# Will this change to a Trainium2 kernel pass its check?

The kernel runs 3 model parts in a row (pe, gru, lumina) on the 8 cores of one Trainium2 chip. It is written with Tile and Bass and kept as a source tree under src/, which a build step joins into one file. The check builds it, runs it in the instruction-level simulator with the race detector on, and compares the outputs with a reference. The source before the change passes.

## The change

~~~diff
--- a/src/common/banks.py
+++ b/src/common/banks.py
@@ -10,7 +10,6 @@
     ("max_first", (1, 2, 3, 4), "att", "att", ("max",)),
     ("score", (3, 4, 5), "att", "att", ("max_first",)),
     ("out", (6, 7), "att", "att", ()),
-    ("mod", (5, 7), "att", "att", ("score", "out")),
     ("own", (1, 2), "att", "att", ("max", "max_first")),
     ("wo0", (0,), "att", "att", ("max",)),
     ("norm0", (1, 2), "att", "att", ("max", "max_first", "own")),
--- a/src/lumina/mod.py
+++ b/src/lumina/mod.py
@@ -1,8 +1,7 @@
-from src.common import banks, vectors
+from src.common import vectors
 from src.common.names import ACT, P
 from src.lumina.config import GAIN_A, GAIN_M, KC, SHIFT_A, SHIFT_M
-BANKS = banks.of("mod")
-THIRD = 384
+AT = 400
 def vector(k, which, c=0, count=1):
     at = KC * which + c
     return k.sb.l_mod[:, :, :].rearrange("p r j -> p (r j)")[:, at : at + count]
@@ -15,30 +14,21 @@
     k.pool.chain(nc.gpsimd.tensor_mul(sb.l_c0[:, :], sb.l_th[:, :], cond))
     k.pool.chain(nc.gpsimd.tensor_add(sb.l_c0[:, :], sb.l_c0[:, :], cond))
     return k.pool.mark(nc.gpsimd.tensor_scalar_mul(sb.l_silu[:, :], sb.l_c0[:, :], 0.5))
-def rows(k, silu, marks, half):
-    nc, sb, n, part = k.nc, k.sb, THIRD, len(marks)
+def columns(k, silu, blocks, bank):
+    nc, sb = k.nc, k.sb
     k.pe.after(k.pool, silu)
-    if part >= 2:
-        k.pe.after(k.act, marks[part - 2])
     for i in range(3):
         k.stream.wait(k.pe, f"l_mod{i}")
-    ps = sb.bank(BANKS[part % 2])[:, 0:n]
-    for c in range(KC // 2 * half, KC // 2 * (half + 1)):
-        j, lhs = c % 4, sb.l_silu[:, c : c + 1].broadcast_to([P, 32])
-        rhs = sb.l_w_mod[:, c, part * n : (part + 1) * n]
-        inst = nc.tensor.matmul(ps[32 * j : 32 * j + 32], lhsT=lhs, rhs=rhs, start=c < 4, stop=c >= KC - 4, skip_group_check=True)
-    if half:
-        k.act.after(k.pe, k.pe.mark(inst))
-        marks.append(k.act.mark(nc.scalar.copy(sb.l_mrow[:, part * n : (part + 1) * n], ps)))
-def columns(k, mark):
-    nc, sb = k.nc, k.sb
-    k.pe.after(k.act, mark)
-    for j in range(9):
-        inst = nc.tensor.matmul(sb.bank(BANKS[1])[:, j : j + 1], lhsT=sb.l_mrow[:, j * P : (j + 1) * P], rhs=sb.k_32th[:, :], start=True, stop=True)
+    for j in blocks:
+        for c in range(KC):
+            out, w = sb.bank(bank)[:, AT + j : AT + j + 1], sb.l_w_mod[:, c, j * P : (j + 1) * P]
+            inst = nc.tensor.matmul(out, lhsT=w, rhs=sb.l_silu[:, c : c + 1], start=(c == 0), stop=(c == KC - 1), skip_group_check=True)
     return k.pe.mark(inst)
-def keep(k, mark):
+def keep(k, blocks, bank, mark):
+    cols, n = slice(blocks.start, blocks.stop), len(blocks)
     k.dve.after(k.pe, mark)
-    return k.dve.mark(k.nc.vector.tensor_add(k.sb.l_modown[:, :], k.sb.bank(BANKS[1])[:, 0:9], vectors.col(k, "lumina_b_mod", 0, 9)))
+    ps = k.sb.bank(bank)[:, AT + blocks.start : AT + blocks.stop]
+    return k.dve.mark(k.nc.vector.tensor_add(k.sb.l_modown[:, cols], ps, vectors.col(k, "lumina_b_mod", blocks.start, n)))
 def send(k, read, past):
     for line, m in (*past, (k.dve, read)):
         k.pool.after(line, m)
--- a/src/lumina/plan.py
+++ b/src/lumina/plan.py
@@ -11,7 +11,6 @@
     ("l_w_up", W0 + 59904, (P, 12, 512), BF, "gru", "l_ff"),
     ("l_w_down", W0 + 72192, (P, 4, 1536), BF, "gru", "l_down"),
     ("l_silu", 3264, (P, 12), BF, "start", "wo"),
-    ("l_mrow", A0 + 52736, (P, 1152), BF, "att", "att"),
     ("l_modown", 3296, (P, 9), F32, "start", "gru"),
     ("l_mod", 3360, (P, 8, 9), F32, "start", "end"),
     ("l_g1", 3648, (P, 12), F32, "start", "end"),
--- a/src/pe/attention.py
+++ b/src/pe/attention.py
@@ -58,14 +58,17 @@
 def outputs(k, job):
     tiles = CHUNKS[job[0]][3] // P
     return k.sb.bank(BANKS_OUT[job[1]])[:, 0 : tiles * EACH].rearrange("p (t e) -> p t e", e=EACH)
+def hold(k, s, job):
+    j, h = job
+    k.pe.after(k.dve, s.divided.get((j - 1, h)))
+    for pair in s.kept.get(j - 1, ()) if h == 1 else ():
+        k.pe.after(*pair)
 def value(k, s, job, t, tiles):
     sb, (j, h) = k.sb, job
     n = CHUNKS[j][3]
     probs, out = (sb.pe_PT0, sb.pe_PT1)[h], outputs(k, job)
     if t == 0:
-        k.pe.after(k.dve, s.divided.get((j - 1, h)))
-        for pair in s.kept.get(j - 1, ()) if h == 1 else ():
-            k.pe.after(*pair)
+        hold(k, s, job)
     for u in range(t, t + tiles):
         inst = softmax.weigh_unit(k, out, sb.pe_va[:, u, h, 0:EACH], probs[:, u, 0:n], s.scored[job, t], u == 0, u == TILES - 1)
     s.weighed[j, h, t + tiles - 1] = k.pe.mark(inst)
@@ -106,7 +109,7 @@
     k.pe.after(k.pool, p.blank)
     k.pe.after(k.act, n.copied[TILES - 1])
     return State(k)
-def run(k, p, s, after_maxes, read):
+def run(k, p, s, after_maxes, ahead, behind):
     for i in (1, 2):
         p.turns[i, 1].hold(k.pe)
     for which in range(2):
@@ -120,12 +123,15 @@
         maxes.pop(0)()
         call()
     k.pe.after(*s.wide_first.read[s.wide_first.count - 1])
-    k.pe.after(k.dve, read[0])
     beside = len(maxes)
     for i in range(len(units) + 2 + TURN):
         for call in later[i]:
             call()
         if i < len(units):
+            job = units[i][0]
+            if i and job not in (units[i - 1][0], JOBS[-1]):
+                hold(k, s, job)
+                ahead(JOBS.index(job), BANKS_OUT[job[1]])
             score(k, s, *units[i])
         if i in p.late:
             p.late[i]()
@@ -140,6 +146,8 @@
             k.pe.after(k.dve, p.values[2])
             value(k, s, job, t, tiles)
             if t + tiles == TILES:
+                if job not in (JOBS[0], JOBS[-1]):
+                    later[i + DIVIDE].append(lambda job=job: behind(JOBS.index(job), BANKS_OUT[job[1]], s.weighed[*job, TILES - 1]))
                 later[i + DIVIDE].append(lambda job=job: divide(k, s, job))
                 if job[1] == 1:
                     later[i + TURN] += [lambda j=job[0]: turn(k, s, j), lambda j=job[0]: keep(k, s, j)]
--- a/src/pe/first.py
+++ b/src/pe/first.py
@@ -1,8 +1,9 @@
 from src.common import banks, rope, vectors
+from src.common.warm import warm
 from src.lumina import mod
 from src.pe import attention, norm, project
 from src.pe.config import CHUNKS, TILES, by_block
-IDLE = {0: 6, 1: 4}
+IDLE = {0: 6, 1: 4, 2: 3, 3: 3}
 def blank(k, i):
     sb, j, h = k.sb, i // 2 % 2, i % 2
     cols = slice(640 * j, 640 * j + 640)
@@ -80,6 +81,8 @@
     f.gain()
     f.turn(3)
     f.bias()
+    f.value_bias()
+    warm(k, project.BANK_SPARE, 3)
     f.stats(4)
     f.columns()
     f.stats(5)
@@ -91,7 +94,6 @@
     f.product(0, 1)
     f.turn(4)
     f.product(0, 0)
-    f.value_bias()
     f.scale(5)
     f.turn(5)
     f.table(0)
--- a/src/pe/layer.py
+++ b/src/pe/layer.py
@@ -41,7 +41,7 @@
         k.pool.after(k.dve, projected.turns[2, 0].raw)
         k.sp.after(k.pool, k.pool.mark(nc.gpsimd.memset(sb.pe_xo[:, 1], 0.0)))
         load.own_rows(k, loads.own)
-        k.stream.each(down, 3, 2, [(k.pe, k.mod)])
+        k.stream.each(down[2:], 3, 2)
     projected.late[2] = load_behind_projections
     def after_maxes():
         own.append(output.Own(k, loads.own, s.wide.read[s.wide.count - 1]))
@@ -49,16 +49,15 @@
         own.append(t)
         products = [lambda m=m: t.products(range(m, m + 2), free) for m in range(0, 8, 2)]
         return [*own[0].calls(), *products, lambda: t.residual(own[0].mark)]
-    def columns():
-        k.mod = mod.columns(k, rows[-1])
-        read.append(mod.keep(k, k.mod))
-    rows, product = [], projected.beside[6]
-    for i in range(6):
-        projected.beside[i] = lambda i=i: mod.rows(k, projected.silu, rows, i % 2)
-    projected.beside[6] = lambda: (product(), columns())
-    attention.run(k, projected, s, after_maxes, read)
-    (own, first_tokens), read = own, read[0]
+    blocks = lambda n: range(2 * n - 2, 9 if n == 4 else 2 * n)
+    def columns(n, bank):
+        k.mod = mod.columns(k, projected.silu, blocks(n), bank)
+    def keep(n, bank, mark):
+        read.append(mod.keep(k, blocks(n), bank, mark))
+    attention.run(k, projected, s, after_maxes, columns, keep)
+    (own, first_tokens), read = own, read[-1]
     k.x.off(k.sp, "mix2")
+    k.stream.each(down[:2], 2, 2, [(k.pe, k.mod)])
     k.stream.each(down_last, 2, 8)
     h2, parts = output.run(k, s, own.mark, first_tokens, lambda i, ready: mlp.first_part(k, i, ready), lambda mark, cols: mlp.move_residual(k, mark, cols))
     mod.send(k, read, [h2])
--- a/src/pe/plan.py
+++ b/src/pe/plan.py
@@ -38,8 +38,8 @@
     ("pe_x2", A0, (P, 8, 160), F32, "up", "l_wo"),
     ("pe_c0", A0 + 21728, (P, 8, FIRST), F32, "att", "wo"),
     ("pe_x2b0", A0 + 27328, (P, 8, FIRST), BF, "att", "att"),
-    ("pe_sq0", A0 + 42080, (P, 8, FIRST), BF, "att", "wo"),
-    ("pe_h2a", A0 + 43104, (P, 8, FIRST), BF, "att", "wo"),
+    ("pe_sq0", A0 + 48640, (P, 8, FIRST), BF, "att", "wo"),
+    ("pe_h2a", W_QKV + 5120, (P, 8, FIRST), BF, "att", "wo"),
     ("pe_rs0", A0 + 52224, (P, 2, FIRST), F32, "att", "wo"),
     ("pe_x2b", A0 + 5120, (P, 8, 96), BF, "wo", "wo"),
     ("pe_c", A0 + 7680, (P, 8, 64), F32, "wo", "wo"),
~~~

## Review

The diff moves pe_sq0 and pe_h2a in src/pe/plan.py, drops l_mrow, reorders streams of down and moves value_bias. The first question, from the src/pe/plan.py hunk: where do A0 and W_QKV lie, and which tiles of that plan share bytes with the two new places while they live?

~~~text
$ cat -n src/pe/plan.py | sed -n '1,75p'
1	from src.common.names import BF, F32, P
2	from src.pe.config import FIRST
3	W_QKV, W_O, W_UP, W_DN, A0 = 4096, 10240, 26624, 92160, 157696
4	X_TILES = W_DN + 45056
5	DN_COLS = 6 * P
6	ROWS = (
7	    ("w_qkv", W_QKV, (P, 3, 8, P), BF, "start", "qkv"),
8	    ("w_qkvg", W_DN + 27648, (P, 3, 8, P), BF, "start", "qkv"),
9	    ("w_o", W_O, (P, 8, 1024), BF, "start", "wo"),
10	    ("w_up", W_UP, (P, 8, 8, 512), BF, "start", "up"),
11	    ("w_dn_last", W_DN, (P, 32, 2 * P), BF, "att", "l_wo"),
12	    ("w_dn", W_DN + 16384, (P, 32, DN_COLS), BF, "att", "down"),
13	    ("pe_x", X_TILES, (P, 10, 1024), BF, "start", "qkv"),
14	    ("pe_hT", A0, (P, 8, 1280), BF, "start", "qkv"),
15	    ("pe_hn", W_DN + 33792, (P, 4, 1024), BF, "start", "qkv"),
16	    ("pe_qb", A0 + 20736, (P, 2, 2, 512), BF, "start", "qkv"),
17	    ("pe_t1", A0 + 26624, (P, 2, 512), BF, "start", "qkv"),
18	    ("pe_t2", W_DN + 41984, (P, 2, 512), BF, "start", "qkv"),
19	    ("pe_cvb", A0 + 28672, (P, P), F32, "start", "qkv"),
20	    ("pe_qa", A0 + 29184, (P, 2, 1280), BF, "start", "att"),
21	    ("pe_ka", A0 + 34304, (P, 2, 1280), BF, "start", "att"),
22	    ("pe_va", A0 + 39424, (P, 10, 2, 66), BF, "start", "att"),
23	    ("pe_cosT", A0 + 44544, (P, 1280), BF, "start", "qkv"),
24	    ("pe_sinT", A0 + 47104, (P, 1280), BF, "start", "qkv"),
25	    ("pe_mixall", A0 + 49664, (P, 8, 160), BF, "start", "wo"),
26	    ("v_bqkv", A0 + 53504, (1, 3, P), BF, "start", "qkv"),
27	    ("pe_angn", A0 + 52224, (P, 2, 10, 32), BF, "start", "qkv"),
28	    ("pe_angx", A0 + 42080, (P, 8, 2, 32, 2), BF, "start", "qkv"),
29	    ("pe_PT0", A0, (P, 10, 512), BF, "att", "att"),
30	    ("pe_PT1", A0 + 10240, (P, 10, 512), BF, "att", "att"),
31	    ("pe_m2", A0 + 20480, (P, 2, 4, 2), F32, "att", "att"),
32	    ("pe_m1", A0 + 20608, (P, 2, 4), BF, "att", "att"),
33	    ("pe_mixt", A0 + 20672, (P, 4, P), BF, "att", "att"),
34	    ("pe_rl", A0 + 21696, (P, 2, 4), F32, "att", "att"),
35	    ("pe_mix", A0 + 24768, (P, 8, 160), BF, "att", "wo"),
36	    ("pe_xo", A0 + 44544, (P, 2, 1024), BF, "att", "att"),
37	    ("pe_x2e", W_QKV, (P, 8, 160), F32, "att", "up"),
38	    ("pe_x2", A0, (P, 8, 160), F32, "up", "l_wo"),
39	    ("pe_c0", A0 + 21728, (P, 8, FIRST), F32, "att", "wo"),
40	    ("pe_x2b0", A0 + 27328, (P, 8, FIRST), BF, "att", "att"),
41	    ("pe_sq0", A0 + 42080, (P, 8, FIRST), BF, "att", "wo"),
42	    ("pe_h2a", A0 + 43104, (P, 8, FIRST), BF, "att", "wo"),
43	    ("pe_rs0", A0 + 52224, (P, 2, FIRST), F32, "att", "wo"),
44	    ("pe_x2b", A0 + 5120, (P, 8, 96), BF, "wo", "wo"),
45	    ("pe_c", A0 + 7680, (P, 8, 64), F32, "wo", "wo"),
46	    ("pe_cb", A0 + 11776, (P, 8, 32), F32, "wo", "wo"),
47	    ("pe_sq", A0 + 12800, (P, 8, 96), BF, "wo", "wo"),
48	    ("pe_h2", A0 + 15360, (P, 8, 96), BF, "wo", "up"),
49	    ("pe_rstd", A0 + 17920, (P, 2, 96), F32, "wo", "wo"),
50	    ("pe_hid", A0 + 29184, (P, 32, 160), BF, "wo", "l_wo"),
51	    ("pe_y0", A0 + 19200, (P, 8, 160), BF, "down", "l_wo"),
52	    ("pe_y0n", A0 + 21760, (P, 2, 1024), BF, "down", "l_wo"),
53	)
~~~

In src/pe/plan.py pe_x2e ends at W_QKV+5120 and w_o starts at 10240 (W_QKV+6144), so pe_h2a sits between if it takes 1024 bytes as its old spacing implies; pe_sq0 sits between the end of pe_xo (A0+48640) and pe_mixall (A0+49664). Next, from the src/lumina/plan.py hunk: which lumina tiles overlap those bytes, and which phases do they span?

~~~text
$ cat -n src/lumina/plan.py | sed -n '1,50p'
1	from src.common.names import BF, F32, P
2	from src.pe.plan import A0, W_DN
3	W0 = 68608
4	V0 = 4096
5	L0, L1 = A0, A0 + 29184 + 18048
6	ROWS = (
7	    ("l_w_qkv", W0, (P, 12, 576), BF, "down", "l_qkv"),
8	    ("l_w_o", W0 + 13824, (P, 2, 1536), BF, "down", "l_wo"),
9	    ("l_w_mod", W_DN, (P, 12, 1152), BF, "start", "qkv"),
10	    ("l_w_gate", W0 + 47616, (P, 12, 512), BF, "gru", "l_ff"),
11	    ("l_w_up", W0 + 59904, (P, 12, 512), BF, "gru", "l_ff"),
12	    ("l_w_down", W0 + 72192, (P, 4, 1536), BF, "gru", "l_down"),
13	    ("l_silu", 3264, (P, 12), BF, "start", "wo"),
14	    ("l_mrow", A0 + 52736, (P, 1152), BF, "att", "att"),
15	    ("l_modown", 3296, (P, 9), F32, "start", "gru"),
16	    ("l_mod", 3360, (P, 8, 9), F32, "start", "end"),
17	    ("l_g1", 3648, (P, 12), F32, "start", "end"),
18	    ("l_g2", 3712, (P, 12), F32, "start", "end"),
19	    ("l_th", 3776, (P, 12), F32, "start", "gru"),
20	    ("l_c0", 3872, (P, 12), F32, "start", "gru"),
21	    ("l_nT", L0 + 25856, (P, 6, 32), BF, "l_in", "l_in"),
22	    ("l_cx", L0 + 26240, (P, 6, 32), F32, "l_in", "l_in"),
23	    ("l_sqx", L0 + 27008, (P, 6, 32), BF, "l_in", "l_in"),
24	    ("l_rx", L0 + 27392, (P, 2, 32), F32, "l_in", "l_in"),
25	    ("l_nall", L0 + 7680, (P, 8, 6, 32), BF, "up", "l_qkv"),
26	    ("l_sh", 3936, (P, 12), BF, "start", "end"),
27	    ("l_brow", W0 + 22272, (P, 576), BF, "gru", "l_qkv"),
28	    ("l_f0", L0 + 5120, (P, 576), F32, "gru", "l_in"),
29	    ("l_f1", L0 + 10752, (P, 576), F32, "gru", "l_in"),
30	    ("l_f2", L0 + 13056, (P, 576), F32, "gru", "l_in"),
31	    ("l_f3", L0 + 15360, (P, 576), F32, "gru", "l_in"),
32	    ("l_f4", L0 + 52480, (P, 576), F32, "gru", "l_in"),
33	    ("l_f5", W0 + 19968, (P, 576), F32, "gru", "l_in"),
34	    ("l_xT", L1, (P, 12, 32), BF, "l_in", "l_wo"),
35	    ("l_angx", W0 + 84480, (P, 8, 2, 32, 2), BF, "gru", "l_in"),
36	    ("l_angn", L0 + 7424, (P, 2, 2, 32), BF, "up", "l_in"),
37	    ("l_cosT", W0 + 86784, (P, 256), BF, "gru", "l_qkv"),
38	    ("l_sinT", W0 + 87296, (P, 256), BF, "gru", "l_qkv"),
39	    ("l_recv", V0, (P, 8, 384), BF, "l_in", "l_down"),
40	    ("l_h2all", V0 + 6144, (P, 8, 12, 32), BF, "l_in", "l_ff"),
41	    ("l_sq", V0 + 18432, (P, 3, 256), BF, "l_qkv", "l_qkv"),
42	    ("l_rs", V0 + 19968, (P, 3, 256), F32, "l_qkv", "l_qkv"),
43	    ("l_ln", V0 + 23040, (P, 3, 256), F32, "l_qkv", "l_qkv"),
44	    ("l_qg", V0 + 26112, (P, 3, 256), BF, "l_qkv", "l_qkv"),
45	    ("l_t1", V0 + 27648, (P, 3, 256), BF, "l_qkv", "l_qkv"),
46	    ("l_t2", V0 + 29184, (P, 3, 256), BF, "l_qkv", "l_qkv"),
47	    ("l_qa", W_DN + 19456, (P, 3, 256), BF, "gru", "l_att"),
48	    ("l_ka", W_DN + 20992, (P, 3, 256), BF, "gru", "l_att"),
49	    ("l_va", W_DN + 22528, (P, 2, 3, 128), BF, "gru", "l_att"),
50	    ("l_PT", V0 + 35328, (P, 3, 2, 256), BF, "l_att", "l_att"),
~~~

The lumina plan puts none of its listed rows up to l_PT with phase att on those bytes, but l_w_mod is at W_DN with 12x1152 BF columns (27648 bytes), so it ends at W_DN+27648: it covers all 16384 bytes of w_dn_last and overlaps w_dn (W_DN+16384). From the src/pe/layer.py hunk: which part of down loads into which columns, on which queue, and what waits for the reads of l_w_mod?

~~~text
$ cat -n src/pe/layer.py | sed -n '1,80p'
1	from src.common import consts, tables, vectors
2	from src.common.lines import Batch
3	from src.gru import layer as gru_layer
4	from src.lumina import layer as lumina_layer
5	from src.lumina import load as lumina_load
6	from src.lumina import mod
7	from src.pe import attention, first, load, mlp, output
8	from src.pe.config import TILES
9	class Loads:
10	    def __init__(self, k):
11	        tc = k.tc
12	        self.early, self.late, self.consts, self.qkv = (Batch(tc, n) for n in ("early", "late", "consts", "qkv"))
13	        self.angles, self.own = (Batch(tc, "angles"), Batch(tc, "angles_rest")), Batch(tc, "own")
14	        self.x = [Batch(tc, f"x{t}") for t in range(TILES)]
15	def start(k):
16	    loads = Loads(k)
17	    first, rest = loads.angles
18	    behind = {4: lambda: vectors.load_early(k, loads.early), 5: lambda: load.angles(k, first, slice(0, 4))}
19	    load.x_and_weights(k, loads.x, loads.qkv, behind)
20	    consts.load(k, loads.consts)
21	    tables.use(k, tables.GATES)
22	    load.angles(k, rest, slice(4, TILES))
23	    k.pid = k.nc.partition_id()
24	    for key, out, in_ in lumina_load.mod_weights(k):
25	        k.stream.push(key, out, in_)
26	    vectors.load_late(k, loads.late)
27	    return loads
28	def run(k):
29	    nc, sb = k.nc, k.sb
30	    loads = start(k)
31	    loads.x[TILES - 1].done(k.sp)
32	    down, down_last = load.down_weights(k)
33	    for key, out, in_ in (*load.output_weights(k), *load.up_weights(k)):
34	        k.stream.push(key, out, in_)
35	    projected, s = first.run(k, loads)
36	    own, read = [], []
37	    def load_behind_projections():
38	        k.sp.after(k.pe, projected.last)
39	        k.sp.after(k.pe, projected.turns[2, 0].turned)
40	        k.sp.after(k.dve, projected.turns[2, 0].raw)
41	        k.pool.after(k.dve, projected.turns[2, 0].raw)
42	        k.sp.after(k.pool, k.pool.mark(nc.gpsimd.memset(sb.pe_xo[:, 1], 0.0)))
43	        load.own_rows(k, loads.own)
44	        k.stream.each(down, 3, 2, [(k.pe, k.mod)])
45	    projected.late[2] = load_behind_projections
46	    def after_maxes():
47	        own.append(output.Own(k, loads.own, s.wide.read[s.wide.count - 1]))
48	        t, free = output.Tokens(k, 0, k.dve), [s.narrow.read[s.narrow.count - 1]]
49	        own.append(t)
50	        products = [lambda m=m: t.products(range(m, m + 2), free) for m in range(0, 8, 2)]
51	        return [*own[0].calls(), *products, lambda: t.residual(own[0].mark)]
52	    def columns():
53	        k.mod = mod.columns(k, rows[-1])
54	        read.append(mod.keep(k, k.mod))
55	    rows, product = [], projected.beside[6]
56	    for i in range(6):
57	        projected.beside[i] = lambda i=i: mod.rows(k, projected.silu, rows, i % 2)
58	    projected.beside[6] = lambda: (product(), columns())
59	    attention.run(k, projected, s, after_maxes, read)
60	    (own, first_tokens), read = own, read[0]
61	    k.x.off(k.sp, "mix2")
62	    k.stream.each(down_last, 2, 8)
63	    h2, parts = output.run(k, s, own.mark, first_tokens, lambda i, ready: mlp.first_part(k, i, ready), lambda mark, cols: mlp.move_residual(k, mark, cols))
64	    mod.send(k, read, [h2])
65	    act = mlp.up(k, h2, parts)
66	    tables.use(k, tables.GATES)
67	    for line in (k.act, k.dve):
68	        k.x.departed(line, k.x.so_far())
69	        k.x.off(line, "mix2")
70	    gru_layer.prefetch(k, lumina_load.projection_weights(k))
71	    lumina_layer.prefetch_early(k)
72	    k.gains = mod.gains(k)
73	    entry = gru_layer.Entry(k, gru_layer.small_loads(k, [(k.pe, k.up_done[0])]))
74	    angles = lumina_layer.Angles(k)
75	    y = mlp.down(k, act, entry.chunk)
76	    return y, entry, angles
~~~

Layer.py line 44 loaded all of down with a wait on (k.pe, k.mod); the change loads down[2:] without that wait and down[:2] after attention behind k.mod, then down_last at line 62. Open hazards: column ranges of down[2:] against l_w_mod, key order on the stream, and readers of down. Where in src are down_weights and the stream's each, push and wait defined and used?

~~~text
$ grep -rnE 'down_weights|class Stream|stream\.|w_dn|def each|def push|pe_down|k\.mod\b' src
src/pe/output.py:41:            k.stream.wait(k.pe, f"w_o{i}")
src/pe/layer.py:25:        k.stream.push(key, out, in_)
src/pe/layer.py:32:    down, down_last = load.down_weights(k)
src/pe/layer.py:34:        k.stream.push(key, out, in_)
src/pe/layer.py:44:        k.stream.each(down, 3, 2, [(k.pe, k.mod)])
src/pe/layer.py:53:        k.mod = mod.columns(k, rows[-1])
src/pe/layer.py:54:        read.append(mod.keep(k, k.mod))
src/pe/layer.py:62:    k.stream.each(down_last, 2, 8)
src/pe/mlp.py:12:        k.stream.wait(k.pe, f"w_up{j // 4}")
src/pe/mlp.py:70:                    k.stream.wait(k.pe, f"w_dn{j // 4}")
src/pe/mlp.py:71:            inst = nc.tensor.matmul(ps, lhsT=sb.w_dn[:, j, m * P : (m + 1) * P], rhs=sb.pe_hid[:, j], start=(j == 0), stop=(j == HC - 1))
src/pe/mlp.py:83:            k.stream.wait(k.pe, "w_dn_last")
src/pe/mlp.py:87:            inst = k.nc.tensor.matmul(self.ps, lhsT=k.sb.w_dn_last[:, j, self.cols], rhs=k.sb.pe_hid[:, j], start=(j == 0), stop=(j == HC - 1), skip_group_check=True)
src/pe/plan.py:11:    ("w_dn_last", W_DN, (P, 32, 2 * P), BF, "att", "l_wo"),
src/pe/plan.py:12:    ("w_dn", W_DN + 16384, (P, 32, DN_COLS), BF, "att", "down"),
src/pe/load.py:27:def down_weights(k):
src/pe/load.py:30:    out = [(f"w_dn{g}", sb.w_dn[:, j], src[:, j, 0:DN_COLS]) for g, j in enumerate(groups)]
src/pe/load.py:31:    return out, [("w_dn_last", sb.w_dn_last[:, :, :], src[:, :, DN_COLS:1024])]
src/gru/output.py:18:            k.stream.wait(k.pe, f"g_w_o{i}")
src/gru/layer.py:10:            k.stream.pieces(key, parts, [(k.pe, mark), (k.pool, k.x2_moved), (k.dve, k.x2_read)])
src/gru/steps.py:38:        k.stream.wait(k.pe, f"g_w_back{i}")
src/gru/steps.py:68:        k.stream.wait(k.pe, f"g_w_in{i}")
src/common/stream.py:2:class Stream:
src/common/stream.py:8:    def push(self, key, out, in_, free=(), most=LANES):
src/common/stream.py:21:    def each(self, loads, most, chunks, free=()):
src/lumina/output.py:11:        k.stream.wait(k.pe, f"l_w_o{i}")
src/lumina/layer.py:4:        k.stream.push(key, out, in_, [(k.pe, k.up_done[7])])
src/lumina/layer.py:10:            self.k.stream.pieces(key, pieces, self.free, 4)
src/lumina/layer.py:14:            self.k.stream.pieces(key, pieces, self.free, 4)
src/lumina/mlp.py:13:            k.stream.wait(k.pe, f"{key}{i_half}")
src/lumina/mlp.py:50:    k.stream.wait(k.pe, "l_down")
src/lumina/plan.py:75:MIDDLE_USE = ("k_mats", "k_eps", "v_cols", "w_dn_last", "pe_hid", "pe_x2", "pe_y0", "pe_y0n", "g_yT", "g_y1", "l_mod", "l_g2", "l_recv", "l_x2", "l_xT", "l_x2b", "l_c", "l_sq2", "l_rstd", "l_h2", "l_h2all", "l_rsall", "l_w_gate", "l_w_up", "l_sh2", "l_bgu")
src/lumina/mod.py:24:        k.stream.wait(k.pe, f"l_mod{i}")
src/lumina/fold.py:13:            self.k.stream.wait(line, f"l_qkv{i}")
~~~

src/pe/load.py lines 27-31 key the groups w_dn0 upward and src/pe/mlp.py line 70 waits on w_dn{j // 4}, so two four-row groups of 1536 bytes a row would reach W_DN+28672, past the end of l_w_mod. Next: does src/common/stream.py carry each key's lane and count independently of issue order, and can one load stand in the way of another on its engine?

~~~text
$ cat -n src/common/stream.py | sed -n '1,60p'
1	LANES = 6
2	class Stream:
3	    def __init__(self, tc, sp):
4	        self.sp = sp
5	        self.sems = [tc.alloc_semaphore(f"stream_{i}") for i in range(LANES)]
6	        self.count = 0
7	        self.at = {}
8	    def push(self, key, out, in_, free=(), most=LANES):
9	        i, lane = self.count, self.count % LANES
10	        if i >= most:
11	            self.arrived(self.sp, i - most)
12	        for line, mark in free:
13	            self.sp.after(line, mark)
14	        self.sp.e.dma_start(out=out, in_=in_).then_inc(self.sems[lane], 16)
15	        self.at[key] = i
16	        self.count += 1
17	    def pieces(self, key, parts, free=(), most=LANES):
18	        for i, (out, in_) in enumerate(parts):
19	            self.push((key, i), out, in_, free, most)
20	        self.at[key] = self.count - 1, len(parts)
21	    def each(self, loads, most, chunks, free=()):
22	        for key, out, in_ in loads:
23	            parts = [(out[:, i : i + chunks], in_[:, i : i + chunks]) for i in range(0, out.shape[1], chunks)]
24	            self.pieces(key, parts, free, most)
25	    def wait(self, line, key):
26	        last, count = self.at[key] if isinstance(self.at[key], tuple) else (self.at[key], 1)
27	        for i in range(max(last - count + 1, last - LANES + 1), last + 1):
28	            self.arrived(line, i)
29	    def arrived(self, line, i):
30	        lane, value = i % LANES, 16 * (i // LANES + 1)
31	        name = f"stream_{lane}"
32	        if line.seen.get(name, 0) < value:
33	            line.e.wait_ge(self.sems[lane], value)
34	            line.seen[name] = value
~~~

Still with the question on each and lanes pending from src/common/stream.py, the groups from src/pe/load.py line 27 need their lengths. Which j rows does each group hold, and what does down_weights or own_rows write besides w_dn and pe_xo?

~~~text
$ cat -n src/pe/load.py | sed -n '1,60p'
1	from concourse import bass
2	from src.pe.config import TILES
3	from src.pe.plan import DN_COLS
4	def x_and_weights(k, tiles, weights, behind):
5	    names = iter(enumerate(("pe_w_q", "pe_w_k", "pe_w_v")))
6	    for t in range(TILES):
7	        tiles[t].load(k.nc.sync, k.sb.pe_x[:, t], k.ins["pe_x"][t * 128 : (t + 1) * 128, :])
8	        if t in (2, 3, 4):
9	            i, name = next(names)
10	            weights.load(k.nc.sync, k.sb.w_qkv[:, i], k.ins[name][:, :].rearrange("(p k) n -> p k n", k=8))
11	        behind.get(t, lambda: None)()
12	def angles(k, batch, tiles):
13	    for i, name in enumerate(("pe_cos", "pe_sin")):
14	        batch.load(k.nc.sync, k.sb.pe_angn[:, i, tiles], k.ins[name][:, :].rearrange("(t p) d -> p t d", p=128)[:, tiles])
15	def own_rows(k, batch):
16	    nc, sb = k.nc, k.sb
17	    x = k.ins["pe_x"][:, :].rearrange("(i c b) d -> c i b d", c=8, b=16)
18	    mine = x[bass.ds(k.pid, 1)]
19	    batch.load(nc.sync, sb.pe_xo[:, 0], mine[0:1, 0:8].squeeze(0))
20	    batch.load(nc.sync, sb.pe_xo[0:32, 1], mine[0:1, 8:10].squeeze(0))
21	def output_weights(k):
22	    src = k.ins["pe_w_o"][:, :].rearrange("(k p) n -> p k n", p=128)
23	    return [(f"w_o{i}", k.sb.w_o[:, 4 * i : 4 * i + 4], src[:, 4 * i : 4 * i + 4]) for i in range(2)]
24	def up_weights(k):
25	    src = k.ins["pe_w_up"][:, :].rearrange("(k p) (g n) -> p g k n", p=128, n=512)
26	    return [(f"w_up{g}", k.sb.w_up[:, g], src[:, g]) for g in range(8)]
27	def down_weights(k):
28	    src, sb = k.ins["pe_w_down"][:, :].rearrange("(j p) n -> p j n", p=128), k.sb
29	    groups = [slice(4 * g, 4 * g + 4) for g in range(8)]
30	    out = [(f"w_dn{g}", sb.w_dn[:, j], src[:, j, 0:DN_COLS]) for g, j in enumerate(groups)]
31	    return out, [("w_dn_last", sb.w_dn_last[:, :, :], src[:, :, DN_COLS:1024])]
~~~

Every down group holds four rows of 1536 bytes, so down[2:] starts at W_DN+28672, past l_w_mod's end at W_DN+27648, and down[:2] covers the overlap. Stream lanes follow issue order; push number i waits for piece i-most once i has reached most. Now the new pe_h2a place (9216-10240): src/lumina/plan.py imports A0 and W_DN and has rows at 4096 onward, so which rows elsewhere are placed in low memory or near A0+48640?

~~~text
$ grep -rnE '^[A-Z0-9_, ]+ = .*[0-9]{4}|"(g|k|v|x)_?[a-z0-9_A-Z]*", .*\(.*(BF|F32)|import .*(A0|W_QKV|W_DN)' src
src/pe/config.py:2:TOKENS, WIDTH, HIDDEN = 1280, 1024, 4096
src/pe/config.py:8:CHUNKS = ((0, 4, 0, 512, 64, 0), (4, 4, 512, 512, 64, 64), (8, 2, 1024, 256, 32, 128))
src/pe/plan.py:3:W_QKV, W_O, W_UP, W_DN, A0 = 4096, 10240, 26624, 92160, 157696
src/pe/plan.py:4:X_TILES = W_DN + 45056
src/pe/plan.py:26:    ("v_bqkv", A0 + 53504, (1, 3, P), BF, "start", "qkv"),
src/gru/plan.py:2:from src.pe.plan import A0, W_DN
src/gru/plan.py:3:W0 = 4096
src/gru/plan.py:4:G0 = A0 + 29184 + 10240
src/gru/plan.py:6:    ("g_w_in", W0, (P, 6, 2304), BF, "down", "gru"),
src/gru/plan.py:7:    ("g_w_back", W0 + 27648, (P, 6, 2304), BF, "down", "gru"),
src/gru/plan.py:8:    ("g_w_o", W0 + 55296, (P, 6, 768), BF, "down", "l_wo"),
src/gru/plan.py:9:    ("g_h", G0, (P, 192), F32, "down", "gru"),
src/gru/plan.py:10:    ("g_hs", G0 + 768, (P, 192), F32, "gru", "gru"),
src/gru/plan.py:11:    ("g_hb", G0 + 1536, (P, 192), BF, "down", "gru"),
src/gru/plan.py:12:    ("g_hT", G0 + 1920, (P, 6, 7, 32), BF, "down", "l_wo"),
src/gru/plan.py:13:    ("g_zh", G0 + 4608, (P, 192), F32, "gru", "gru"),
src/gru/plan.py:14:    ("g_nu", G0 + 5376, (P, 192), F32, "gru", "gru"),
src/gru/plan.py:15:    ("g_zhb", G0 + 6144, (P, 192), BF, "gru", "gru"),
src/gru/plan.py:16:    ("g_nub", G0 + 6528, (P, 192), BF, "gru", "gru"),
src/gru/plan.py:17:    ("g_b_in", G0 + 6912, (1, 2304), BF, "down", "gru"),
src/gru/plan.py:18:    ("g_b_o", G0 + 11520, (1, 768), BF, "down", "l_wo"),
src/gru/plan.py:19:    ("g_r", A0 + 25856, (P, 192), F32, "gru", "gru"),
src/gru/plan.py:20:    ("g_z", A0 + 26624, (P, 192), F32, "gru", "gru"),
src/gru/plan.py:21:    ("g_n", A0 + 27392, (P, 192), F32, "gru", "gru"),
src/gru/plan.py:22:    ("g_t", A0 + 28160, (P, 192), F32, "gru", "gru"),
src/gru/plan.py:23:    ("g_y1", W_DN + 16384, (P, 2, 768), BF, "gru", "l_wo"),
src/gru/plan.py:24:    ("g_yT", A0 + 17664, (P, 6, 64), BF, "gru", "l_wo"),
src/common/arena.py:3:FIRST, END = 16512, 229344
src/common/consts.py:5:    ("k_mats", 0, (P, 4, P), BF, "start", "end"),
src/common/consts.py:6:    ("k_minus", 1024, (P, P), BF, "start", "end"),
src/common/consts.py:7:    ("k_neghalf", 3200, (P, 1), F32, "start", "end"),
src/common/consts.py:8:    ("k_eps", 3232, (P, 2), F32, "start", "end"),
src/common/consts.py:9:    ("k_32th", 3968, (P, 1), BF, "start", "end"),
src/common/vectors.py:16:    ("v_rows", 1792, (P, P), BF, "start", "att"),
src/common/vectors.py:17:    ("v_cols", 2048, (P, P), F32, "start", "end"),
src/common/vectors.py:18:    ("v_bols", 2560, (P, 8), F32, "start", "end"),
src/common/vectors.py:19:    ("v_bdls", 2592, (P, 8), F32, "start", "end"),
src/common/vectors.py:20:    ("v_ba", 2624, (P, 8), BF, "start", "end"),
src/common/vectors.py:21:    ("v_ga", 1536, (P, 8), BF, "start", "end"),
src/common/vectors.py:22:    ("v_gaf", 1568, (P, 8), F32, "start", "end"),
(49 lines in all)
~~~

In src/gru/plan.py g_w_in starts at 4096 with 27648 bytes, phase down, so it lies over pe_h2a's new bytes 9216-10240; of the printed gru rows only g_b_in (A0+46336 to A0+50944, from phase down) lies on A0+48640 to A0+49664. The stream grep showed src/gru/layer.py line 10 pushing pieces. Which marks do the g_w_in pieces wait for?

~~~text
$ cat -n src/gru/layer.py | sed -n '1,30p'
1	from src.common import banks, tables
2	from src.common.lines import Batch
3	from src.common.warm import warm
4	from src.gru import load, output, state, steps
5	def prefetch(k, between):
6	    up, first = k.up_done, load.input_weights(k)
7	    between = [(key, [(out, in_)]) for key, out, in_ in between]
8	    for items, mark in ((first[:3], k.wo_done), (first[3:], up[0]), (load.recurrent_weights(k), up[3]), (between, up[7]), (load.output_weights(k), up[7])):
9	        for key, parts in items:
10	            k.stream.pieces(key, parts, [(k.pe, mark), (k.pool, k.x2_moved), (k.dve, k.x2_read)])
11	def small_loads(k, free):
12	    batch = Batch(k.tc, "gru_small")
13	    for line, mark in free:
14	        k.pool.after(line, mark)
15	    load.small(k, batch)
16	    return batch
17	class Entry:
18	    def __init__(self, k, small):
19	        self.k, self.g, self.small, self.blank = k, steps.Steps(), small, state.blank(k)
20	    def chunk(self, c, mark):
21	        if c == 0:
22	            state.first(self.k, self.g, self.small, self.blank)
23	        self.last = mark
24	def run(k, entry, start, fold, angles):
25	    g, late = entry.g, output.Output(k, 2, 1, banks.of("late"))
26	    def seed():
27	        k.pe.after(k.act, fold.rows)
28	        warm(k, banks.of("warm_gru"), 2)
29	        late.seed()
30	    def beside(parts):
~~~

The g_w_in waits are pending from src/gru/layer.py; the other side is who touches pe_h2a and pe_sq0. The grep over src named src/pe/output.py line 41, and layer.py line 63 calls output.run with mlp.first_part. Which engines in src/pe/output.py write and read the two moved tiles, and behind which marks?

~~~text
$ cat -n src/pe/output.py | sed -n '20,99p'
20	            k.dve.after(k.pe, k.pe.mark(inst))
21	            k.dve.after(k.pool, k.cols)
22	            rows = slice(4 * half, 4 * half + 4)
23	            bias = sb.v_bols[:, rows].unsqueeze(2).broadcast_to([P, 4, OWN])
24	            self.mark = k.dve.mark(nc.vector.tensor_tensor(out=sb.pe_x2e[:, rows], in0=ps, in1=bias, op=ALU.add))
25	class Tokens:
26	    def __init__(self, k, j, line):
27	        sb, (_, _, _, _, n, at) = k.sb, CHUNKS[j]
28	        self.k, self.j, self.line, self.cols = k, j, line, slice(at, at + n)
29	        self.bank = sb.bank(banks.of(f"wo{j}"))[:, 0 : KC * n].rearrange("p (m t) -> p m t", t=n)
30	        self.x = sb.pe_x2e[:, :, self.cols]
31	        if j == 0:
32	            self.c, self.xb, sq, rs, self.h2 = sb.pe_c0[:, :, :], sb.pe_x2b0[:, :, :], sb.pe_sq0[:, :, :], sb.pe_rs0[:, :, :], sb.pe_h2a[:, :, :]
33	        else:
34	            c, late = (sb.pe_c, sb.pe_cb)[j - 1], slice(at - FIRST, at - FIRST + n)
35	            self.c, self.xb, sq, rs, self.h2 = c[:, :, :], sb.pe_x2b[:, :, late], sb.pe_sq[:, :, late], sb.pe_rstd[:, :, late], sb.pe_h2[:, :, late]
36	        self.norm = norm.Stepwise(k, line, self.x, self.xb, self.c, sq, rs, WIDTH, consts.eps(k, EPS), banks.of(f"norm{j}"))
37	    def products(self, chunks=range(KC), free=()):
38	        k, sb = self.k, self.k.sb
39	        k.x.arrived(k.pe, f"mix{self.j}")
40	        for i in range(2):
41	            k.stream.wait(k.pe, f"w_o{i}")
42	        for pair in free:
43	            k.pe.after(*pair)
44	        for m in chunks:
45	            for r in range(KC):
46	                w = sb.w_o[:, r, m * P : (m + 1) * P]
47	                inst = k.nc.tensor.matmul(self.bank[:, m], lhsT=w, rhs=sb.pe_mixall[:, r, self.cols], start=m + r == 0, stop=r == KC - 1, skip_group_check=True)
48	        if KC - 1 in chunks:
49	            self.projected = k.pe.mark(inst)
50	    def residual(self, x_mark):
51	        k, nc = self.k, self.k.nc
52	        k.dve.after(k.pe, self.projected)
53	        k.dve.after(k.dve, x_mark)
54	        k.dve.chain(nc.vector.tensor_mul(self.c, self.bank, self.norm.wide(vectors.col(k, "pe_ls_a", 0, KC))))
55	        self.mark = k.dve.mark(nc.vector.tensor_add(self.x, self.c, self.x))
56	        self.line.after(k.dve, self.mark)
57	        self.rounded = self.line, self.line.mark((nc.scalar.copy if self.line is k.act else nc.vector.tensor_copy)(self.xb, self.x))
58	    def sums(self):
59	        self.norm.sums(self.mark, self.rounded, vectors.col(self.k, "pe_g_m", 0, KC))
60	    def root(self):
61	        self.norm.root()
62	    def finish(self):
63	        return self.k.dve, self.norm.finish(self.h2, vectors.col(self.k, "pe_b_m", 0, KC))
64	def run(k, s, x_mark, first, part, move):
65	    second, third, parts = Tokens(k, 1, k.act), Tokens(k, 2, k.act), []
66	    scores = s.score_ring.read[s.score_ring.count - 1]
67	    first.sums()
68	    first.root()
69	    second.products(free=[(k.dve, first.mark)])
70	    ready = first.finish()
71	    second.residual(x_mark)
72	    parts.append(part(0, (ready, scores)))
73	    move(second.mark, slice(0, second.cols.stop))
74	    second.sums()
75	    third.products(free=[scores])
76	    k.wo_done = third.projected
77	    third.residual(x_mark)
78	    move(third.mark, third.cols)
79	    parts.append(part(1, ()))
80	    second.root()
81	    for pair in s.kept[LAST]:
82	        k.pe.after(*pair)
83	    third.sums()
84	    k.x2_read = third.norm.centred
85	    second.finish()
86	    parts.append(part(2, ()))
87	    third.root()
88	    tables.use(k, tables.GELU)
89	    done = third.finish()
90	    parts.append(part(3, ()))
91	    return done, parts
~~~

gru/layer.py lines 8-10 free the first three g_w_in items after k.wo_done, k.x2_moved and k.x2_read. In output.py wo_done is third.projected, before part(1), and x2_read is third.norm.centred, before part(2) and part(3). Next, from the mlp.first_part calls: which of the parts 0 to 3 read pe_h2a, and what else waits on them before the prefetch?

~~~text
$ cat -n src/pe/mlp.py | sed -n '1,58p'
1	from src.common import banks, vectors
2	from src.common.names import ACT, ALU, P
3	from src.pe.config import FIRST, HIDDEN, KC, OWN
4	from src.pe.plan import DN_COLS
5	HC = HIDDEN // P
6	BANKS, BANKS_FIRST, BANKS_DOWN = banks.of("up"), banks.of("up0"), banks.of("down")
7	NOW = DN_COLS // P
8	def gelu(k, j, cols, ps):
9	    return k.nc.scalar.activation(out=k.sb.pe_hid[:, j, cols], in_=ps, func=ACT.Gelu_apprx_tanh, bias=vectors.col(k, "pe_b_up", j), scale=1.0)
10	def product(k, j, c, out, rhs, start):
11	    if j % 4 == 0 and c == 0:
12	        k.stream.wait(k.pe, f"w_up{j // 4}")
13	    w = k.sb.w_up[:, j // 4, c, (j % 4) * P : (j % 4 + 1) * P]
14	    return k.nc.tensor.matmul(out, lhsT=w, rhs=rhs[:, c], start=start, stop=(c == KC - 1), skip_group_check=True)
15	def first_outs(k, part):
16	    ps, each = k.sb.bank(BANKS_FIRST[part]), HC // 4
17	    return [(each * part + i, ps[:, i * FIRST : (i + 1) * FIRST]) for i in range(each)]
18	def first_part(k, part, ready):
19	    for pair in ready:
20	        k.pe.after(*pair)
21	    for i, (j, out) in enumerate(first_outs(k, part)):
22	        for c in range(KC):
23	            inst = product(k, j, c, out, k.sb.pe_h2a, i + c == 0)
24	    return k.pe.mark(inst)
25	def up(k, ready, parts):
26	    nc, sb = k.nc, k.sb
27	    act, early = {}, [(part, *out) for part in range(4) for out in first_outs(k, part)]
28	    def take_early():
29	        part, j, out = early.pop(0)
30	        k.act.after(k.pe, parts[part])
31	        gelu(k, j, slice(0, FIRST), out)
32	    for _ in range(HC // 4):
33	        take_early()
34	    k.pe.after(*ready)
35	    for j in range(HC):
36	        ps = sb.bank(BANKS[j % 4])[:, 0 : OWN - FIRST]
37	        k.pe.after(k.act, act.get(j - 4))
38	        for c in range(KC):
39	            inst = product(k, j, c, ps, sb.pe_h2, c == 0)
40	        k.act.after(k.pe, k.pe.mark(inst))
41	        act[j] = k.act.mark(gelu(k, j, slice(FIRST, OWN), ps))
42	        if early:
43	            take_early()
44	        if j % 4 == 3:
45	            k.up_done[j // 4] = k.pe.n
46	    return act
47	def move_residual(k, mark, cols):
48	    k.pool.after(k.dve, mark)
49	    bias = k.sb.v_bdls[:, :].unsqueeze(2).broadcast_to([P, KC, cols.stop - cols.start])
50	    k.x2_moved = k.pool.mark(k.nc.gpsimd.tensor_add(k.sb.pe_x2[:, :, cols], k.sb.pe_x2e[:, :, cols], bias))
51	def output_chunk(k, y, m, ps, mark):
52	    k.dve.after(k.pe, mark)
53	    y[m] = k.dve.mark(
54	        k.nc.vector.scalar_tensor_tensor(
55	            out=k.sb.pe_y0[:, m], in0=ps, scalar=vectors.col(k, "pe_ls_m", m), in1=k.sb.pe_x2[:, m], op0=ALU.mult, op1=ALU.add
56	        )
57	    )
58	def down(k, act, follow):
~~~

first_part line 23 reads pe_h2a on PE in every part, and output.py issues parts 2 and 3 after the three marks freeing the first g_w_in items are set, so those marks cannot cover them. One figure decides it, from first = load.input_weights in gru/layer.py line 6: does one of the first three items write row 1 of g_w_in (8704-13312), over pe_h2a at 9216-10240?

~~~text
$ grep -rnE 'def input_weights|g_w_in|g_w_back|range\(|slice\(|return |FIRST =' src/gru/load.py
4:    return [(out[:, i * n : (i + 1) * n], in_[:, i * n : (i + 1) * n]) for i in range(2)]
5:def input_weights(k):
6:    src = k.ins["gru_w_in"][:, :].rearrange("(k p) n -> p k n", p=128)
7:    return [(f"g_w_in{c}", halves(k.sb.g_w_in[:, c], src[:, c])) for c in range(KC)]
9:    return [(f"{name}{i}", dst[at : at + n, chunk], src[unit : unit + n, :]) for i, (chunk, at, unit, n) in enumerate(UNIT_ROWS)]
11:    return [(key, halves(out, in_)) for key, out, in_ in by_unit("g_w_back", k.sb.g_w_back, k.ins["gru_w_back"])]
13:    return [(key, [(out, in_)]) for key, out, in_ in by_unit("g_w_o", k.sb.g_w_o, k.ins["gru_w_o"])]
16:    batch.load(nc.gpsimd, sb.g_b_in[:, :], ins["gru_b_in"][:].rearrange("(r n) -> r n", r=1))
17:    batch.load(nc.gpsimd, sb.g_b_o[:, :], ins["gru_b_o"][:].rearrange("(r n) -> r n", r=1))
18:    for j in range(GROUPS):
19:        for twice in range(2):
~~~

Item g_w_in1 is one of first[:3] and writes row 1, whose first half is 4096+4608=8704 to 8704+2304=11008: it covers pe_h2a. Other open hazards lie in the src/pe/attention.py hunk. Can hold and behind, run ahead of a unit's score, wait for a divide or kept pair not yet issued, or meet value in the out bank?

~~~text
$ cat -n src/pe/attention.py | sed -n '80,158p'
80	    wide = rec.unsqueeze(2).broadcast_to([P, tiles, 64])
81	    s.divided[job] = k.dve.mark(k.nc.vector.tensor_mul(sb.pe_mixt[:, 0:tiles, 64 * h : 64 * h + 64], out[:, :, 0:64], wide))
82	def turn(k, s, j):
83	    sb, tiles = k.sb, CHUNKS[j][3] // P
84	    k.pe.after(k.dve, s.divided[j, 1])
85	    for t in range(tiles):
86	        inst = k.nc.tensor.transpose(turned(k, j, t), sb.pe_mixt[:, t], sb.k_ident[:, :])
87	    s.turned[j] = k.pe.mark(inst)
88	def turned(k, j, t):
89	    bank, at = (BANKS_OUT[1 - t], 0) if j == LAST else (BANKS_OUT[1], t)
90	    return k.sb.bank_bf(bank)[:, at * P : (at + 1) * P]
91	def keep(k, s, j):
92	    sb, nc, (_, _, _, n, each, own) = k.sb, k.nc, CHUNKS[j]
93	    s.kept[j] = []
94	    parts = ((0, 1, k.act, nc.scalar.copy), (1, 1, k.dve, nc.vector.tensor_copy)) if j == LAST else ((0, n // P, k.dve, nc.vector.tensor_copy),)
95	    for t, tiles, line, copy in parts:
96	        owners = P // each
97	        src = k.sb.bank_bf(BANKS_OUT[1 - t])[:, 0 : tiles * P].rearrange("p (c w) -> p c w", w=each)
98	        line.after(k.pe, s.turned[j])
99	        s.kept[j].append((line, line.mark(copy(sb.pe_mix[:, owners * t : owners * (t + tiles), own : own + each], src))))
100	    for pair in s.kept[j]:
101	        k.pool.after(*pair)
102	    k.x.scatter(f"mix{j}", sb.pe_mixall[:, :, own : own + each], sb.pe_mix[:, :, own : own + each], apart=j == LAST)
103	def begin(k, p, n):
104	    for which in range(2):
105	        p.turns[0, which].hold(k.pe)
106	    k.pe.after(k.pool, p.blank)
107	    k.pe.after(k.act, n.copied[TILES - 1])
108	    return State(k)
109	def run(k, p, s, after_maxes, read):
110	    for i in (1, 2):
111	        p.turns[i, 1].hold(k.pe)
112	    for which in range(2):
113	        k.pe.after(k.act, p.raw[2, which])
114	    k.pe.after(*s.early_ring.read[s.early_ring.count - 1])
115	    tables.use(k, tables.ATTENTION)
116	    maxes = s.maxes
117	    units = [unit for job in JOBS for unit in units_of(job)]
118	    later, last = defaultdict(list), []
119	    for call in p.beside:
120	        maxes.pop(0)()
121	        call()
122	    k.pe.after(*s.wide_first.read[s.wide_first.count - 1])
123	    k.pe.after(k.dve, read[0])
124	    beside = len(maxes)
125	    for i in range(len(units) + 2 + TURN):
126	        for call in later[i]:
127	            call()
128	        if i < len(units):
129	            score(k, s, *units[i])
130	        if i in p.late:
131	            p.late[i]()
132	        while maxes and len(maxes) > beside - (i + 1 - WAIT) * beside / (len(units) - SPARE - WAIT):
133	            maxes.pop(0)()
134	            if not maxes:
135	                last = after_maxes()
136	        if last:
137	            last.pop(0)()
138	        if 2 <= i < len(units) + 2:
139	            job, t, tiles = units[i - 2]
140	            k.pe.after(k.dve, p.values[2])
141	            value(k, s, job, t, tiles)
142	            if t + tiles == TILES:
143	                later[i + DIVIDE].append(lambda job=job: divide(k, s, job))
144	                if job[1] == 1:
145	                    later[i + TURN] += [lambda j=job[0]: turn(k, s, j), lambda j=job[0]: keep(k, s, j)]
146	    for call in last:
147	        call()
148	    return s
~~~

No divide or kept pair is awaited before it is issued in the lines read: divides and keeps come from later[i] before hold, and hold(j,h) asks for job j-1. The full exchange, bank neighbours and value_bias order were not read. The open question for the check: does the race detector report the unordered g_w_in1 load against parts 2 and 3 on pe_h2a?

## Verdict

1. The change computes the modulation columns inside attention, splits the w_dn loads, and moves pe_sq0 and pe_h2a. 2. w_dn: l_w_mod ends at W_DN+27648. down[2:] starts at W_DN+28672; down[:2] and down_last come after k.mod (src/pe/layer.py). Closed for l_w_mod; for other tenants above it the waits of lines 38-42 remain, not traced to every reader. 3. pe_sq0 lies between pe_xo and pe_mixall (src/pe/plan.py). 4. hold and the columns wait for earlier divides and keeps; no cycle is seen in attention.py lines 125-145, though bank neighbours and the value_bias move stay open, weighed lower. 5. pe_h2a now lies at 9216-10240. g_w_in starts at 4096 with 4608-byte rows (src/gru/plan.py line 6), so the first half of item g_w_in1 writes 8704-11008 over it. 6. That item is in first[:3] and waits for k.wo_done (third.projected), k.x2_moved and k.x2_read (src/gru/layer.py lines 8-10). All three marks are taken in the run of src/pe/output.py (k.x2_moved through move, src/pe/mlp.py line 50) before part(2) and part(3), whose matmuls on PE read pe_h2a (src/pe/mlp.py line 23). The old place, A0+43104 onward, lay outside g_w_in. 7. Nothing read orders the prefetch on SP after those matmuls; the stream's own wait concerns earlier loads. This weighs most: a write races with reads of pe_h2a.

Forecast: data race.

## The check

~~~text
tile_stack_pe_gru_lumina.py: 47 modules, 2404 lines
E   concourse.bass_interp.WorkerRaceCondition: Worker process crashed during simulation: 1 (exit code 1), 2 (exit code 1), 3 (exit code 1), 4 (exit code 1), 5 (exit code 1), 6 (exit code 1), 7 (exit code 1), 8 (exit code 1)
E   Worker 1 raised bass_rust.RaceCondition: Single-core race (core 0)
E   WRITE(timed_kernel/g_w_in_156) without proper synchronization with prior op READ(timed_kernel/pe_h2a_145) which is PE instruction #1202, but this WRITE is only synchronized with PE instructions through #1121. The current op is SDMA packets on HWDGE queue of SP (qSPDynamicHW) engines 0,1,2,3,4,5,6,7,8,9,10,11,12,13,14,15 (#74 on engine 0).
E   Prior Instruction I-2312 :  PE Matmult out=[dt.float32@psum_banks_set+576:[[4096, 128], [1, 64]]] in=[dt.bfloat16@timed_kernel/pe_h2a_145_set:[[512, 128], [1, 64]], dt.bfloat16@timed_kernel/w_up_113_set+24704:[[32768, 128], [1, 128]]] start_tensor_calc=False stop_tensor_calc=False tile_size=(128, 128) tile_position=(0, 0)  layer=timed_kernel
E   Current Instruction I-2762 :  SP DMACopy out=[dt.bfloat16@timed_kernel/g_w_in_156_set+2304:[[13824, 128], [1, 1152]]] in=[dt.bfloat16@gru_w_in_set+294912:[[2304, 128], [1, 1152]]] queue=qSPDynamicHW mode=Copy oob_is_err=True cce_op=AluOpType.bypass single_packet=False ant_dge_precooked=True  update:S[stream_5]+=16 layer=timed_kernel
E   Prior READ AP: PhysicalAccessPattern(ap=[[512, 128], [1, 64]], offset=0, dtype=dt.bfloat16, dynamic_ap_info=None, memref='timed_kernel/pe_h2a_145', memsetref='timed_kernel/pe_h2a_145_set', shape_register=None, bass_ap=None)
E   Current WRITE AP: PhysicalAccessPattern(ap=[[13824, 128], [1, 1152]], offset=2304, dtype=dt.bfloat16, dynamic_ap_info=None, memref='timed_kernel/g_w_in_156', memsetref='timed_kernel/g_w_in_156_set', shape_register=None, bass_ap=None)
E   Shadow view of prior READ:1027
E   Shadow view of current WRITE:1327
E   Prior Instruction Traceback:
E     File "test_sim_stack_pe_gru_lumina.py", line 1161, in test_tile_stack_pe_gru_lumina
E       _rtest()
E     File "test_sim_stack_pe_gru_lumina.py", line 867, in test_tile_stack_pe_gru_lumina
E       _ret = tile_stack_pe_gru_lumina_kernel(tc, ins, outs)
E     File "src/main.py:35, in tile_stack_pe_gru_lumina_kernel
E       schedule__run(k)
E     File "src/schedule.py:15, in schedule__run
E       schedule__stages(k)
E     File "src/schedule.py:21, in schedule__stages
E       y, entry, angles = pe_layer__run(k)
E     File "src/pe/layer.py:62, in pe_layer__run
E       h2, parts = pe_output__run(k, s, own.mark, first_tokens, lambda i, ready: pe_mlp__first_part(k, i, ready), lambda mark, cols: pe_mlp__move_residual(k, mark, cols))
E     File "src/pe/output.py:90, in pe_output__run
E       parts.append(part(3, ()))
E     File "src/pe/layer.py:62, in <lambda>
E       h2, parts = pe_output__run(k, s, own.mark, first_tokens, lambda i, ready: pe_mlp__first_part(k, i, ready), lambda mark, cols: pe_mlp__move_residual(k, mark, cols))
E     File "src/pe/mlp.py:23, in pe_mlp__first_part
E       inst = pe_mlp__product(k, j, c, out, k.sb.pe_h2a, i + c == 0)
E     File "src/pe/mlp.py:14, in pe_mlp__product
E       return k.nc.tensor.matmul(out, lhsT=w, rhs=rhs[:, c], start=start, stop=(c == pe_config__KC - 1), skip_group_check=True)
E   Current Instruction Traceback:
E     File "test_sim_stack_pe_gru_lumina.py", line 1161, in test_tile_stack_pe_gru_lumina
E       _rtest()
E     File "test_sim_stack_pe_gru_lumina.py", line 867, in test_tile_stack_pe_gru_lumina
E       _ret = tile_stack_pe_gru_lumina_kernel(tc, ins, outs)
E     File "src/main.py:35, in tile_stack_pe_gru_lumina_kernel
E       schedule__run(k)
E     File "src/schedule.py:15, in schedule__run
E       schedule__stages(k)
E     File "src/schedule.py:21, in schedule__stages
...
E     File "src/common/stream.py:14, in push
E       self.sp.e.dma_start(out=out, in_=in_).then_inc(self.sems[lane], 16)
E   caused by RuntimeError: in instruction I-2762: OpDebugInfo(OpDebugInfoData { op_name: None, tensorizer_id: None, filename: Some("tile_stack_pe_gru_lumina.py"), lineno: Some(148), bass_funcname: Some("common_stream__Stream.push"), kernel_name: Some("test_tile_stack_pe_gru_lumina:timed_kernel"), 
E   (The other workers' errors are in this exception's `raised`, and on stderr.)
1 failed
~~~

## Finding the cause

The check gave data race: g_w_in's row-1 item, an SP DMA at element offset 2304, overwrites pe_h2a while synchronized with PE only through #1121, short of the part(3) read #1202. The old place A0+43104 overlaps g_hT (A0+41344 to A0+44032) in src/gru/plan.py, phase down. Which lines of src/gru write g_hT, and on which waits does its blanking stand?

~~~text
$ grep -rnE 'def blank|g_hT|g_hb|up_done|after\(|memset' src/gru/state.py
17:    dst = sb.g_hT[:, :, s, at : at + SEQ]
19:    k.act.after(k.pe, marks[0])
21:    k.dve.after(k.pe, marks[1])
27:    g.state[-1] = k.dve.mark(k.nc.vector.tensor_copy(k.sb.g_h[:, :], k.sb.g_hb[:, :]))
28:    k.act.after(k.pool, blank)
29:    k.dve.after(k.pool, blank)
30:    keep_turned(k, g, 0, turn_part(k, k.sb.g_hb, k.sb.k_ident, 0, True, True))
31:def blank(k):
32:    return k.pool.chain(k.nc.gpsimd.memset(k.sb.g_hT[:, :, :, :], 0.0))
35:    k.pe.after(k.dve, zh)
37:    k.pe.after(k.dve, new)
~~~

The lines show g_hT blanked by a gpsimd memset on the pool queue. Layer.py line 73 builds small_loads with (k.pe, k.up_done[0]) before Entry blanks, and gru/layer.py lines 13-14 put that wait on the pool queue, so PE reads of A0+43104 made in parts 0 to 3 come first. The question: does returning pe_h2a there clear the race, with pe_sq0 left in its new place?

RaceCondition on core 0: an SP DMA writes g_w_in over pe_h2a, synchronized with PE only through #1121 and so not behind PE #1202, a matmul of part(3) that reads pe_h2a (src/pe/mlp.py line 23). Element offset 2304 is row 1 of g_w_in, first half, bytes 8704-11008; the change put pe_h2a at W_QKV+5120, bytes 9216-10240. The load's marks wo_done, x2_moved and x2_read (src/gru/layer.py lines 8-10) are taken before part(2) and part(3) are issued in src/pe/output.py. At the former place A0+43104 the later tenant g_hT is blanked on the pool queue after up_done[0], which comes after every part. The pe_h2a row of src/pe/plan.py set the race off.

~~~diff
--- a/src/pe/plan.py
+++ b/src/pe/plan.py
@@ -39,7 +39,7 @@
     ("pe_c0", A0 + 21728, (P, 8, FIRST), F32, "att", "wo"),
     ("pe_x2b0", A0 + 27328, (P, 8, FIRST), BF, "att", "att"),
     ("pe_sq0", A0 + 48640, (P, 8, FIRST), BF, "att", "wo"),
-    ("pe_h2a", W_QKV + 5120, (P, 8, FIRST), BF, "att", "wo"),
+    ("pe_h2a", A0 + 43104, (P, 8, FIRST), BF, "att", "wo"),
     ("pe_rs0", A0 + 52224, (P, 2, FIRST), F32, "att", "wo"),
     ("pe_x2b", A0 + 5120, (P, 8, 96), BF, "wo", "wo"),
     ("pe_c", A0 + 7680, (P, 8, 64), F32, "wo", "wo"),
~~~

The race between g_w_in and pe_h2a disappears, and the kernel likely passes: pe_h2a ends at A0+44128, before pe_xo at A0+44544. The less certain parts are the bank neighbours and the value_bias move, whose lines were not read.

~~~text
tile_stack_pe_gru_lumina.py: 47 modules, 2404 lines
Relative error of output 0 in the simulator: 2.944e-03
Relative error of output 1 in the simulator: 4.072e-03
Relative error of output 2 in the simulator: 4.547e-03
1 passed
~~~

## Why

The change moved pe_h2a in src/pe/plan.py to W_QKV+5120, bytes 9216 to 10240. In src/gru/plan.py g_w_in starts at 4096, and the first half of its row 1 covers 8704 to 11008. The SP load of that half waits for wo_done, x2_moved and x2_read (src/gru/layer.py), all taken before src/pe/output.py issues part(2) and part(3), whose PE matmuls read pe_h2a. The check raised RaceCondition: the g_w_in write was synchronized with PE through #1121, the read was #1202. Restoring only the pe_h2a row to A0+43104 made the check pass, with the rest of the change in place. In these runs, pe_h2a under a load released by marks taken before its last reads failed, while pe_h2a at A0+43104, outside g_w_in, held with those same marks.

Read before the verdict: src/pe/plan.py:1-75, src/lumina/plan.py:1-50, src/pe/layer.py:1-80, src/common/stream.py:1-60, src/pe/load.py:1-60, src/gru/layer.py:1-30, src/pe/output.py:20-99, src/pe/mlp.py:1-58, src/pe/attention.py:80-158.
